# Will this change to a Trainium2 kernel pass its check?

The kernel runs 3 model parts in a row (qwen306, citri, f5) on the 8 cores of one Trainium2 chip. It is written with Tile and Bass and kept as a source tree under src/, which a build step joins into one file. The check builds it, runs it in the instruction-level simulator with the race detector on, and compares the outputs with a reference. The source before the change passes.

## The change

~~~diff
--- a/src/f5/attention.py
+++ b/src/f5/attention.py
@@ -64,32 +64,37 @@
     bias(1, ready[1], SCALE)
     rope(0)
     rope(1)
-    s.ends_at(bias(2, ready[2], 1.0), f["rsA"])
-    s.pe.need(biased[2])
-    turned = s.pe(turn_blocks(s, ar.bank16(5), [cols(f["qb"][:, 2, :], i) for i in range(QT)]))
-    s.act.need(turned)
-    v = s.act(nc.scalar.copy(f["V"][:].rearrange("p i n -> p (i n)"), ar.bank16(5)[:, 0:512]))
-    s.ends_at(v, f["qb"])
+    read = bias(2, ready[2], 1.0)
+    s.ends_at(read, f["rsA"])
     s.ends_at(out[1], f["t1"], f["t2"], f["turn"], f["cosT"], f["sinT"])
     s.ends_at(biased[2], f["bias"], f["qn"])
-    return out[1], v
+    def values():
+        s.pe.need(biased[2])
+        turned = s.pe(turn_blocks(s, ar.bank16(5), [cols(f["qb"][:, 2, :], i) for i in range(QT)]))
+        s.act.need(turned)
+        v = s.act(nc.scalar.copy(f["V"][:].rearrange("p i n -> p (i n)"), ar.bank16(5)[:, 0:512]))
+        s.ends_at(v, f["qb"])
+        return v
+    return out[1], read, values
 def attention(k):
     nc, f = k.nc, k.f
     with Section(k, "f5_attention") as s:
-        ready = qkv(k, s)
+        rotated, read, values = qkv(k, s)
+        ready = [rotated]
         def scores(u, acc):
             i, h = u // 2, 64 * (u % 2)
-            s.pe.need(ready[u > 3])
+            s.pe.need(ready[-1])
             return nc.tensor.matmul(acc[:, 0:512], f["qkT"][h : h + 64, 0, 128 * i : 128 * i + 128], f["qkT"][h : h + 64, 1, :], start=True, stop=True)
         def collect(t, acc):
             for h in (0, 64):
                 dst = f["mS"][h : h + 64, 2 * t : 2 * t + 2, :].rearrange("p s t -> p (s t)")
                 m = s.act(nc.scalar.copy(dst, acc[h : h + 64, 2 * h : 2 * h + 128]))
             return m
-        room = lambda u: (k.arena.bank(u % 4), (a.exp.get(u - 4),))
+        room = lambda u: (k.arena.bank((0, 1, 3, 2)[u % 4]), (a.exp.get(u - 4), read if u == 3 else None))
         a = Attention(k, s, [QT] * QT, f, 0, scores, collect, room, dve_brings=lambda t: t % 2 == 0, idle=WARM["step"], depth=3)
-        for _ in a.run():
-            pass
+        for u in a.run():
+            if u == 0:
+                ready.append(values())
         s.ends_at(a.score[7], f["qkT"])
         s.ends_at(a.out[3], f["mS"])
         s.sp.need(a.out[3])
~~~

## Review

The change moves the turn of V and its copy behind the first yield of the attention run and swaps banks 2 and 3. The question here: how do the lines of src/f5/attention.py place banks, waits and tile ends before the change?

~~~text
$ cat -n src/f5/attention.py | sed -n '1,80p'
1	from concourse import mybir
2	from src.common.attend import Attention
3	from src.common.mm import blocks, chain, cols, turn_blocks
4	from src.common.norm import spread_rstd
5	from src.common.order import Section
6	from src.common.warm import warm
7	from src.f5.setup import scale_weights
8	from src.f5.config import EPS, KT, QT, SCALE, WARM, source
9	ALU, ACT = mybir.AluOpType, mybir.ActivationFunctionType
10	def centre(k):
11	    nc, f, ar = k.nc, k.f, k.arena
12	    with Section(k, "f5_centre") as s:
13	        for i in range(2):
14	            three = slice(3 * i, 3 * i + 3)
15	            m = s.dve(nc.vector.scalar_tensor_tensor(out=f[f"hS{i}"][:], in0=ar.bank(2)[:, 0:64].unsqueeze(1).to_broadcast([128, 3, 64]), scalar=-1.0, in1=k.t["y1T"][:, three, 0:64], op0=ALU.mult, op1=ALU.add))
16	            s.ends_at(m, f[f"hS{i}"])
17	        s.ends_at(m, ar.psum[1], k.t["y1T"])
18	def norm(k):
19	    nc, f, ar = k.nc, k.f, k.arena
20	    with Section(k, "f5_norm") as s:
21	        sq = [s.act(nc.scalar.activation(f["sq"][:, 3 * i : 3 * i + 3, :], f[f"hS{i}"][:], ACT.Square)) for i in range(2)]
22	        wide, m = spread_rstd(k, s, [f["sq"][:, i % 6, :] for i in range(KT)], [sq[i % 6 // 3] for i in range(KT)], 64, 1.0, EPS, 7, f["rs"], f["dg"], WARM["power"], 4)
23	        warm(k, s, WARM["norm"], 4)
24	        s.act.need(m)
25	        m = s.act(nc.scalar.copy(f["rsS"][:], wide))
26	        s.ends_at(m, f["rsS"], f["sq"], ar.psum[3], f["hS0"], f["hS1"])
27	        marks = [s.dve(nc.vector.tensor_scalar(out=f["xb"][:, i, :], in0=k.t["y1T"][:, source(i), 0:64], scalar1=f["mb"][:, i : i + 1], scalar2=None, op0=ALU.add)) for i in range(KT)]
28	        s.ends_at(marks[-1], f["xb"], f["mb"], k.t["y1T"])
29	        scale_weights(k, s)
30	def qkv(k, s):
31	    nc, f, c, ar = k.nc, k.f, k.consts, k.arena
32	    item, loaded = k.stream.use(s, "fqkv")
33	    warm(k, s, WARM["gather"], 5)
34	    s.pe.need(loaded)
35	    rstd = f["rsA"][:].rearrange("p r t -> p (r t)")
36	    biased, out = [], []
37	    def project(j, half):
38	        pairs = [(cols(blocks(item.t, KT)[:, 3 * half + kk, :], j), f[f"hA{half}"][:, :, kk, :]) for kk in range(3)]
39	        return chain(s, ar.bank(j), pairs, first=half == 0, more=half == 0)
40	    def bias(j, m, scale):
41	        s.dve.need(m)
42	        n = s.dve(nc.vector.tensor_tensor(out=f["qn"][:, j, :], in0=ar.bank(j), in1=rstd, op=ALU.mult))
43	        s.act.need(n)
44	        biased.append(s.act(nc.scalar.activation(f["qb"][:, j, :], f["qn"][:, j, :], ACT.Identity, bias=f["bias"][:, j : j + 1], scale=scale)))
45	        return n
46	    def rope(j):
47	        s.pe.need(biased[j])
48	        m = s.pe(nc.tensor.matmul(ar.bank(3 + j), f["turn"][:], f["qb"][:, j, :], start=True, stop=True))
49	        s.dve.need(biased[j])
50	        a = s.dve(nc.vector.tensor_tensor(out=f["t1"][:, j, :], in0=f["qb"][:, j, :], in1=f["cosT"][:], op=ALU.mult))
51	        s.dve.need(m)
52	        b = s.dve(nc.vector.tensor_tensor(out=f["t2"][:, j, :], in0=ar.bank(3 + j), in1=f["sinT"][:], op=ALU.mult))
53	        s.dve.need(a, b)
54	        out.append(s.dve(nc.vector.tensor_tensor(out=f["qkT"][:, j, :], in0=f["t1"][:, j, :], in1=f["t2"][:, j, :], op=ALU.add)))
55	    first = [project(j, 0) for j in range(3)][-1]
56	    s.ends_at(s.pe(first), f["hA0"])
57	    ready = [s.pe(project(j, 1)) for j in range(2)]
58	    s.sp.need(ready[0])
59	    k.stream.pump(s, "fdown1")
60	    ready.append(s.pe(project(2, 1)))
61	    k.stream.free(s, "fqkv", ready[2])
62	    s.ends_at(ready[2], f["hA1"])
63	    bias(0, ready[0], 1.0)
64	    bias(1, ready[1], SCALE)
65	    rope(0)
66	    rope(1)
67	    s.ends_at(bias(2, ready[2], 1.0), f["rsA"])
68	    s.pe.need(biased[2])
69	    turned = s.pe(turn_blocks(s, ar.bank16(5), [cols(f["qb"][:, 2, :], i) for i in range(QT)]))
70	    s.act.need(turned)
71	    v = s.act(nc.scalar.copy(f["V"][:].rearrange("p i n -> p (i n)"), ar.bank16(5)[:, 0:512]))
72	    s.ends_at(v, f["qb"])
73	    s.ends_at(out[1], f["t1"], f["t2"], f["turn"], f["cosT"], f["sinT"])
74	    s.ends_at(biased[2], f["bias"], f["qn"])
75	    return out[1], v
76	def attention(k):
77	    nc, f = k.nc, k.f
78	    with Section(k, "f5_attention") as s:
79	        ready = qkv(k, s)
80	        def scores(u, acc):
~~~

This search asks where the class Attention, the arena banks and bank16 are defined and used, and where turn_blocks is defined, over the whole of src/.

~~~text
$ grep -rnE 'class |def bank|bank16|def turn_blocks|Attention\(|arena\.bank' src
src/citri/mix.py:18:    return k.arena.bank(i % 3)[:, at : at + n]
src/citri/output.py:11:        turned = s.pe(turn_blocks(s, ar.bank16(6), [t["y1T"][:, i, :] for i in range(CT)]))
src/citri/output.py:17:        m = s.act(nc.scalar.copy(t["y1all"][0:88, 0], ar.bank16(6)[0:88, 0:768]))
src/qwen306/mlp.py:56:            m = chain(s, cols(k.arena.bank(bank), m8 - c0), pairs, [ready[kk // 4] for kk in range(HT)])
src/qwen306/mlp.py:117:            m = turn_blocks(s, cols(ar.bank16(0), kk), [q["y0T"][:, kk, :]])
src/qwen306/mlp.py:120:        out = s.act(nc.scalar.copy(q["y0n"][:], ar.bank16(0)))
src/qwen306/attention.py:15:class Woven:
src/qwen306/attention.py:41:            self.a = a = Attention(k, s, [i + 1 for i in ORDER], q, 64, self.scores, self.collect, self.room, lambda u: u < 2 * EARLY or 7 in x.ev_r, lambda t: t in (3, 5))
src/qwen306/qkv.py:8:class Qkv:
src/qwen306/qkv.py:36:        bank = self.k.arena.bank16(TURN_X[i % 2])
src/qwen306/qkv.py:67:        k, s, gain = self.k, self.s, self.k.arena.bank(5)[:, 0:256]
src/qwen306/qkv.py:85:        acc, r = self.k.arena.bank(PROJECT[i % 3]), self.ssh[:, i, :]
src/qwen306/qkv.py:102:        acc = self.k.arena.bank(PROJECT[i % 3])
src/qwen306/qkv.py:124:        bank = self.k.arena.bank16(TURN_HEADS)[:, 0:384]
src/qwen306/oproj.py:16:    turned = s.pe(turn_blocks(s, ar.bank16(4), [cols(q["xo"], kk) for kk in range(KT)]))
src/qwen306/oproj.py:19:    return s.act(nc.scalar.copy(q["xoT"][:].rearrange("p k n -> p (k n)"), ar.bank16(4)))
src/common/mm.py:11:def turn_blocks(s, bank, sources):
src/common/norm.py:11:    sums = k.arena.bank(bank)[0 : squares[0].shape[1], 0:1]
src/common/norm.py:29:    wide = k.arena.bank(bank)[:, 0:n]
src/common/warm.py:5:            m = k.nc.tensor.matmul(k.arena.bank(bank), cols[:, 0:128], cols, start=True, stop=True)
src/common/kit.py:7:class Kit:
src/common/arena.py:8:class Arena:
src/common/arena.py:26:    def bank(self, i):
src/common/arena.py:28:    def bank16(self, i):
src/common/stream.py:4:class Item:
src/common/stream.py:8:class Stream:
src/common/order.py:2:class Mark(NamedTuple):
src/common/order.py:5:class Lane:
src/common/order.py:17:class Section:
src/common/consts.py:5:class Consts:
src/common/consts.py:48:        t = self.kit.arena.bank16(bank)[:, 0:n]
src/common/exchange.py:9:class Group:
src/common/attend.py:3:class Attention:
src/common/attend.py:29:            bank = self.k.arena.bank16(4 + b // 4)
src/common/attend.py:45:            dst, src = self.probT[:, t % 2, 256 * b : 256 * end], self.k.arena.bank16(4 + b // 4)[:, 0 : 256 * (end - b)]
src/common/attend.py:48:        s, acc = self.s, self.k.arena.bank(6)[:, 0:256]
src/common/softmax.py:3:class RowStats:
src/build.py:43:class Module:
src/build.py:112:            self.edit(n.lineno, line.index(n.name.encode(), line.index(b"class " if isinstance(n, ast.ClassDef) else b"def ", n.col_offset) + 4), n.name, self.prefix + n.name)
src/f5/mlp.py:53:            rows = ar.bank16(part)[0:64, 0:WIDE]
(50 lines in all)
~~~

The first lines showed rotations using banks 3 and 4, the V turn using bank 5 and two return marks. The search put Attention in src/common/attend.py, where line 29 and line 45 use bank16 4 + b // 4. The question here: in which order does its run issue scores, turns and the values product, and when does it yield?

~~~text
$ cat -n src/common/attend.py | sed -n '1,80p'
1	from src.common.softmax import RowStats, exp_rows, normalize
2	from src.common.warm import warm
3	class Attention:
4	    def __init__(self, k, s, keys, tensors, stats, scores, collect, room=None, ahead=lambda u: True, dve_brings=lambda t: False, idle=0, depth=1):
5	        self.k, self.s, self.keys = k, s, keys
6	        self.prob = tensors["prob0"], tensors["prob1"]
7	        self.probT, self.v, self.stat = (tensors[n] for n in ("probT", "V", "stat"))
8	        self.emit, self.collect, self.room, self.ahead, self.dve_brings, self.idle = scores, collect, room or self.pairs, ahead, dve_brings, idle
9	        self.resumed, self.depth = False, depth
10	        self.rows = RowStats(self.stat[:, stats:], 2 * len(keys))
11	        self.score, self.exp, self.norm, self.turned, self.back, self.mixed, self.out, self.acc, self.chunks = ({} for _ in range(9))
12	    def p(self, u):
13	        return self.prob[u // 2 % 2][:, u % 2, 0 : 128 * self.keys[u // 2]]
14	    def pairs(self, u):
15	        return self.k.arena.psum[u % 2], (self.exp.get(u - 2),)
16	    def scores(self, u):
17	        self.acc[u], ready = self.room(u)
18	        self.s.pe.need(*ready)
19	        self.score[u] = self.s.pe(self.emit(u, self.acc[u]))
20	    def softmax(self, u):
21	        acc = self.acc[u][:, 0 : 128 * self.keys[u // 2]]
22	        self.exp[u] = exp_rows(self.k, self.s, self.rows, u, acc, self.p(u), self.score.get(u), self.turned.get(u // 2 - 2))
23	    def normalize(self, t):
24	        self.norm[t] = normalize(self.k, self.s, self.rows, 2 * t, [self.p(2 * t), self.p(2 * t + 1)], [self.exp.get(2 * t), self.exp.get(2 * t + 1)])
25	    def turn(self, t):
26	        s, chunks = self.s, []
27	        s.pe.need(self.norm.get(t))
28	        for b in range(0, self.keys[t], 4):
29	            bank = self.k.arena.bank16(4 + b // 4)
30	            s.pe.need(*(self.back[o][b // 4] for o in (t - 1, t - 2) if o in self.back and len(self.back[o]) > b // 4))
31	            for kt in range(b, min(b + 4, self.keys[t])):
32	                for h in range(2):
33	                    at = 256 * (kt - b) + 128 * h
34	                    m = self.k.nc.tensor.transpose(bank[:, at : at + 128], self.prob[t % 2][:, h, 128 * kt : 128 * kt + 128], self.k.consts.ident[:])
35	            chunks.append(s.pe(m))
36	        warm(self.k, s, self.idle, 7)
37	        self.turned[t], self.chunks[t] = chunks[-1], chunks
38	    def bring(self, t):
39	        nc, s, self.back[t] = self.k.nc, self.s, []
40	        for b in range(0, self.keys[t], 4):
41	            on_dve = b == 0 and (self.dve_brings(t) or t > len(self.keys) - 3)
42	            mover = s.dve if on_dve else s.act
43	            mover.need(self.chunks[t][b // 4] if t in self.chunks else None, self.mixed.get(t - 2))
44	            end = min(b + 4, self.keys[t])
45	            dst, src = self.probT[:, t % 2, 256 * b : 256 * end], self.k.arena.bank16(4 + b // 4)[:, 0 : 256 * (end - b)]
46	            self.back[t].append(mover(nc.vector.tensor_copy(dst, src) if on_dve else nc.scalar.copy(dst, src)))
47	    def values(self, t):
48	        s, acc = self.s, self.k.arena.bank(6)[:, 0:256]
49	        s.pe.need(self.out.get(t - 1))
50	        for kt in range(self.keys[t]):
51	            s.pe.need(self.back[t][kt // 4] if t in self.back else None)
52	            m = self.k.nc.tensor.matmul(acc, self.v[:, kt, :], self.probT[:, t % 2, 256 * kt : 256 * kt + 256], start=kt == 0, stop=kt == self.keys[t] - 1)
53	        self.mixed[t] = s.pe(m)
54	        warm(self.k, s, self.idle, 7)
55	        s.act.need(self.mixed[t])
56	        self.out[t] = self.collect(t, acc)
57	    def behind(self, t, h):
58	        if t > 0:
59	            self.turn(t - 1) if h else self.normalize(t - 1)
60	        if t > 1:
61	            self.values(t - 2) if h else self.bring(t - 2)
62	    def run(self):
63	        n = len(self.keys)
64	        for u in range(2 * n):
65	            for v in range(u, u + 1 + self.depth):
66	                if v < 2 * n and v not in self.acc and (v == u or self.ahead(v)):
67	                    self.scores(v)
68	            self.softmax(u)
69	            self.behind(u // 2, u % 2)
70	            yield u
71	        self.normalize(n - 1)
72	        self.bring(n - 2)
73	        self.turn(n - 1)
74	        self.bring(n - 1)
75	        self.values(n - 2)
76	        self.values(n - 1)
77	        last = n - 1
78	        self.lists(self.turned[last], *self.prob, self.k.consts.ident)
79	        self.lists(self.mixed[last], self.probT, self.v, self.k.arena.psum[2])
80	        self.lists(self.norm[last], self.stat)
~~~

The range of src/f5/attention.py read so far stopped at the head of scores on line 80. The question here: what do the remaining lines of attention do after the run, and which marks do they pass on?

~~~text
$ cat -n src/f5/attention.py | sed -n '76,130p'
76	def attention(k):
77	    nc, f = k.nc, k.f
78	    with Section(k, "f5_attention") as s:
79	        ready = qkv(k, s)
80	        def scores(u, acc):
81	            i, h = u // 2, 64 * (u % 2)
82	            s.pe.need(ready[u > 3])
83	            return nc.tensor.matmul(acc[:, 0:512], f["qkT"][h : h + 64, 0, 128 * i : 128 * i + 128], f["qkT"][h : h + 64, 1, :], start=True, stop=True)
84	        def collect(t, acc):
85	            for h in (0, 64):
86	                dst = f["mS"][h : h + 64, 2 * t : 2 * t + 2, :].rearrange("p s t -> p (s t)")
87	                m = s.act(nc.scalar.copy(dst, acc[h : h + 64, 2 * h : 2 * h + 128]))
88	            return m
89	        room = lambda u: (k.arena.bank(u % 4), (a.exp.get(u - 4),))
90	        a = Attention(k, s, [QT] * QT, f, 0, scores, collect, room, dve_brings=lambda t: t % 2 == 0, idle=WARM["step"], depth=3)
91	        for _ in a.run():
92	            pass
93	        s.ends_at(a.score[7], f["qkT"])
94	        s.ends_at(a.out[3], f["mS"])
95	        s.sp.need(a.out[3])
96	        k.stream.pump(s, "fdown3")
~~~

The search showed Mark, Lane and Section in src/common/order.py. The question here: how does a need become an order or a wait, how is None treated, and what does ends_at record?

~~~text
$ cat -n src/common/order.py | sed -n '1,80p'
1	from typing import NamedTuple
2	class Mark(NamedTuple):
3	    lane: object
4	    n: int
5	class Lane:
6	    def __init__(self, engine, sem):
7	        self.engine, self.sem, self.n, self.seen = engine, sem, 0, {}
8	    def __call__(self, inst):
9	        inst.then_inc(self.sem, 1)
10	        self.n += 1
11	        return Mark(self, self.n)
12	    def need(self, *marks):
13	        for m in marks:
14	            if m is not None and self.seen.get(m.lane, 0) < m.n:
15	                self.engine.wait_ge(m.lane.sem, m.n)
16	                self.seen[m.lane] = m.n
17	class Section:
18	    def __init__(self, kit, name):
19	        self.kit, self.name, nc = kit, name, kit.nc
20	        self.pe = Lane(nc.tensor, kit.sems["pe"])
21	        self.act = Lane(nc.scalar, kit.sems["act"])
22	        self.dve = Lane(nc.vector, kit.sems["dve"])
23	        self.pool = Lane(nc.gpsimd, kit.sems["pool"])
24	        self.sp = Lane(nc.sync, kit.sems["sp"])
25	        self.dmas, self.ends, self.done = {}, {}, {}
26	    def __enter__(self):
27	        self.guard = self.kit.tc.tile_critical(name=self.name, done=self.done)
28	        self.guard.__enter__()
29	        return self
30	    def dma(self, sem, out, in_, engine=None):
31	        lane = self.dmas.setdefault(id(sem), Lane(None, sem))
32	        (engine or self.kit.nc.sync).dma_start(out=out, in_=in_).then_inc(sem, 16)
33	        lane.n += 16
34	        return Mark(lane, lane.n)
35	    def ends_at(self, mark, *tensors):
36	        for t in tensors:
37	            self.ends[id(t)] = (t, mark)
38	    def __exit__(self, *exc):
39	        if exc[0] is None:
40	            for t, mark in self.ends.values():
41	                self.done.setdefault((mark.lane.sem, mark.n), []).append(t[:])
42	            for lane in (self.pe, self.act, self.dve, self.pool, self.sp, *self.dmas.values()):
43	                if lane.n:
44	                    self.done.setdefault((lane.sem, lane.n), [])
45	        return self.guard.__exit__(*exc)
~~~

The search showed bank and bank16 at lines 26 and 28 of src/common/arena.py. The question here: which PSUM tensors lie behind banks 0 to 7 and how are SBUF tiles placed?

~~~text
$ cat -n src/common/arena.py | sed -n '1,70p'
1	from concourse import mybir
2	BF16, F32 = mybir.dt.bfloat16, mybir.dt.float32
3	P = 128
4	RING = 126 * 1024
5	KEEP = RING
6	WORK = KEEP + 8192
7	TOTAL = 207 * 1024
8	class Arena:
9	    def __init__(self, nc, stack):
10	        self.nc = nc
11	        self.base = (nc.sbuf_base + 31) // 32 * 32
12	        stack.enter_context(nc.sbuf_tensor("arena", [P, TOTAL], mybir.dt.uint8))
13	        self.placed = {}
14	        self.warm = self.at("warm", [P, 512], BF16, KEEP + 4480)
15	        self.psum = [nc.alloc_psum_tensor(f"pair{i}", [P, 1024], F32) for i in range(4)]
16	    def at(self, name, shape, dtype, offset):
17	        size = 4 if dtype == F32 else 2
18	        for n in shape[1:]:
19	            size *= n
20	        assert offset + size <= TOTAL, (name, offset, size)
21	        t = self.nc.alloc_sbuf_tensor_at(name, list(shape), dtype, offset=self.base + offset)
22	        self.placed[name] = t
23	        return t
24	    def plan(self, table, prefix, base=WORK):
25	        return {n: self.at(f"{prefix}_{n}", shape, dtype, base + off) for n, (off, shape, dtype) in table.items()}
26	    def bank(self, i):
27	        return self.psum[i // 2][:, (i % 2) * 512 : (i % 2 + 1) * 512]
28	    def bank16(self, i):
29	        return self.bank(i).bitcast(BF16)
~~~

The run emits scores 0 to 3 and softmax(0) before it yields 0, so the copy into V now stands behind the first exp. Hazards so far: bank 2 at u 3, bank 3 at u 2, bytes of qb and V against tiles that the first softmax writes, the counts, and queue cycles. The lines of src/common/attend.py ended at the list for stat on line 80. The question here: on which marks do the score banks of the first two PSUM pairs end?

~~~text
$ cat -n src/common/attend.py | sed -n '77,100p'
77	        last = n - 1
78	        self.lists(self.turned[last], *self.prob, self.k.consts.ident)
79	        self.lists(self.mixed[last], self.probT, self.v, self.k.arena.psum[2])
80	        self.lists(self.norm[last], self.stat)
81	        self.lists(self.exp[2 * last + 1], *self.k.arena.psum[0:2])
82	        self.lists(self.out[last], self.k.arena.psum[3])
83	    def lists(self, mark, *tensors):
84	        self.s.ends_at(mark, *tensors)
85	    def pause(self, u):
86	        p, psum = u // 2, self.k.arena.psum
87	        self.lists(self.exp[u], self.prob[p % 2], self.stat, psum[u % 2])
88	        self.lists(self.turned[p - 1], self.prob[(p - 1) % 2], psum[2], self.k.consts.ident)
89	        self.lists(self.score[u + 1], psum[(u + 1) % 2])
90	        self.lists(self.mixed[p - 2], self.probT, self.v)
91	        self.lists(self.out[p - 2], psum[3])
92	    def resume(self, s):
93	        self.s, self.resumed = s, True
94	        for marks in (self.score, self.exp, self.norm, self.turned, self.back, self.mixed, self.out, self.chunks):
95	            marks.clear()
~~~

The search showed RowStats in src/common/softmax.py and attend.py imports exp_rows and normalize from it. The question here: on which engines do these run, and what does each wait for?

~~~text
$ cat -n src/common/softmax.py | sed -n '1,60p'
1	from concourse import mybir
2	ALU, ACT, AX = mybir.AluOpType, mybir.ActivationFunctionType, mybir.AxisListType
3	class RowStats:
4	    def __init__(self, ap, n):
5	        self.nm, self.total, self.rinv = (ap[:, n * i : n * i + n] for i in range(3))
6	def exp_rows(k, s, st, u, scores, p, written, p_free):
7	    col = lambda ap: ap[:, u : u + 1]
8	    s.dve.need(written)
9	    m = s.dve(k.nc.vector.tensor_reduce(out=col(st.nm), in_=scores, axis=AX.X, op=ALU.max, negate=True))
10	    s.act.need(m, p_free)
11	    return s.act(k.nc.scalar.activation(p, scores, ACT.Exp, bias=col(st.nm), accum_out=col(st.total)))
12	def normalize(k, s, st, u, blocks, ready):
13	    nc, n = k.nc, len(blocks)
14	    s.dve.need(*ready)
15	    m = s.dve(nc.vector.reciprocal(out=st.rinv[:, u : u + n], in_=st.total[:, u : u + n]))
16	    s.dve.need(m)
17	    for j, p in enumerate(blocks):
18	        m = s.dve(nc.vector.tensor_scalar(out=p, in0=p, scalar1=st.rinv[:, u + j : u + j + 1], scalar2=None, op0=ALU.mult))
19	    return m
~~~

The search showed a matmul in src/common/warm.py at line 5 that writes a bank given by number. The question here: does a warm matmul carry any wait, and which operands does it read?

~~~text
$ cat -n src/common/warm.py | sed -n '1,15p'
1	def warm(k, s, n, bank):
2	    if n:
3	        cols = k.arena.warm[:]
4	        for _ in range(n):
5	            m = k.nc.tensor.matmul(k.arena.bank(bank), cols[:, 0:128], cols, start=True, stop=True)
6	        s.ends_at(s.pe(m), k.arena.warm, k.arena.psum[bank // 2])
~~~

The Section code showed that ends_at keeps one mark per tensor. Line 6 of warm.py lists the warm bank's PSUM pair under a PE mark, while lists in attend.py can overwrite it. This search asks where the f tiles prob0, prob1, probT, V, stat, qb, qkT and mS are placed or named in the f5 folder.

~~~text
$ grep -rnE '"(prob0|prob1|probT|V|stat|qb|qn|qkT|mS|rsA|t1|t2|turn)"|prob0|plan\(' src/f5
src/f5/setup.py:11:    a = s.pool(nc.gpsimd.memset(f["turn"][:], 0.0))
src/f5/setup.py:15:        half = f["turn"][:].rearrange("p (i e) -> p i e", e=2)[:, :, odd]
src/f5/setup.py:26:    s.ends_at(turn, f["turn"])
src/f5/plan.py:4:    "turn": (5504, [P, P], BF16),
src/f5/plan.py:28:    "rsA": (2048, [P, 8, 64], F32),
src/f5/plan.py:30:    "qn": (36864, [P, 3, 512], F32),
src/f5/plan.py:31:    "qb": (16384, [P, 3, 512], BF16),
src/f5/plan.py:32:    "t1": (59392, [P, 2, 512], BF16),
src/f5/plan.py:33:    "t2": (61440, [P, 2, 512], BF16),
src/f5/plan.py:34:    "qkT": (63488, [P, 2, 512], BF16),
src/f5/plan.py:35:    "V": (65536, [P, 4, 128], BF16),
src/f5/plan.py:38:    "probT": (24576, [P, 2, 1024], BF16),
src/f5/plan.py:39:    "stat": (28672, [P, 32], F32),
src/f5/plan.py:40:    "mS": (28800, [P, 8, 64], BF16),
src/f5/attention.py:35:    rstd = f["rsA"][:].rearrange("p r t -> p (r t)")
src/f5/attention.py:42:        n = s.dve(nc.vector.tensor_tensor(out=f["qn"][:, j, :], in0=ar.bank(j), in1=rstd, op=ALU.mult))
src/f5/attention.py:44:        biased.append(s.act(nc.scalar.activation(f["qb"][:, j, :], f["qn"][:, j, :], ACT.Identity, bias=f["bias"][:, j : j + 1], scale=scale)))
src/f5/attention.py:48:        m = s.pe(nc.tensor.matmul(ar.bank(3 + j), f["turn"][:], f["qb"][:, j, :], start=True, stop=True))
src/f5/attention.py:50:        a = s.dve(nc.vector.tensor_tensor(out=f["t1"][:, j, :], in0=f["qb"][:, j, :], in1=f["cosT"][:], op=ALU.mult))
src/f5/attention.py:52:        b = s.dve(nc.vector.tensor_tensor(out=f["t2"][:, j, :], in0=ar.bank(3 + j), in1=f["sinT"][:], op=ALU.mult))
src/f5/attention.py:54:        out.append(s.dve(nc.vector.tensor_tensor(out=f["qkT"][:, j, :], in0=f["t1"][:, j, :], in1=f["t2"][:, j, :], op=ALU.add)))
src/f5/attention.py:67:    s.ends_at(bias(2, ready[2], 1.0), f["rsA"])
src/f5/attention.py:69:    turned = s.pe(turn_blocks(s, ar.bank16(5), [cols(f["qb"][:, 2, :], i) for i in range(QT)]))
src/f5/attention.py:71:    v = s.act(nc.scalar.copy(f["V"][:].rearrange("p i n -> p (i n)"), ar.bank16(5)[:, 0:512]))
src/f5/attention.py:72:    s.ends_at(v, f["qb"])
src/f5/attention.py:73:    s.ends_at(out[1], f["t1"], f["t2"], f["turn"], f["cosT"], f["sinT"])
src/f5/attention.py:74:    s.ends_at(biased[2], f["bias"], f["qn"])
src/f5/attention.py:83:            return nc.tensor.matmul(acc[:, 0:512], f["qkT"][h : h + 64, 0, 128 * i : 128 * i + 128], f["qkT"][h : h + 64, 1, :], start=True, stop=True)
src/f5/attention.py:86:                dst = f["mS"][h : h + 64, 2 * t : 2 * t + 2, :].rearrange("p s t -> p (s t)")
src/f5/attention.py:93:        s.ends_at(a.score[7], f["qkT"])
src/f5/attention.py:94:        s.ends_at(a.out[3], f["mS"])
~~~

The search put the table in src/f5/plan.py but left prob0 and prob1 unseen. softmax.py showed that exp_rows reduces on DVE, then makes ACT wait for that and for p_free. The question here: at which offsets do prob0, prob1, stat and qb[:, 2] lie?

~~~text
$ cat -n src/f5/plan.py | sed -n '1,80p'
1	from src.common.arena import BF16, F32, P
2	from src.f5.config import PARTS, WIDE
3	KEPT = {
4	    "turn": (5504, [P, P], BF16),
5	    "cosT": (6144, [P, 512], BF16),
6	    "sinT": (7168, [P, 512], BF16),
7	}
8	TABLE = {
9	    "cnat": (74240, [P, 2, 4, 32], BF16),
10	    "c32": (66048, [32, 2, 512], BF16),
11	    "spread": (68096, [32, P], BF16),
12	    "th": (58880, [P, 8], F32),
13	    "sc16": (58912, [P, 8], BF16),
14	    "modS": (58944, [P, 6], F32),
15	    "mod": (58976, [P, 48], F32),
16	    "mod1": (59168, [P, 16], F32),
17	    "mb": (59232, [P, 16], F32),
18	    "bias": (59296, [P, 3], F32),
19	    "rs": (59328, [P, 1], F32),
20	    "sh16": (59360, [P, 8], BF16),
21	    "wt": (59392, [P, 384], F32),
22	    "xb": (0, [P, 8, 64], F32),
23	    "cen": (2048, [P, 8, 64], F32),
24	    "nrm": (4096, [P, 8, 64], F32),
25	    "sq": (6144, [P, 8, 64], BF16),
26	    **{f"hS{i}": (7168 + 384 * i, [P, 3, 64], BF16) for i in range(2)},
27	    "rsS": (7936, [P, 64], F32),
28	    "rsA": (2048, [P, 8, 64], F32),
29	    **{f"hA{i}": (22880 + 3072 * i, [P, 8, 3, 64], BF16) for i in range(2)},
30	    "qn": (36864, [P, 3, 512], F32),
31	    "qb": (16384, [P, 3, 512], BF16),
32	    "t1": (59392, [P, 2, 512], BF16),
33	    "t2": (61440, [P, 2, 512], BF16),
34	    "qkT": (63488, [P, 2, 512], BF16),
35	    "V": (65536, [P, 4, 128], BF16),
36	    "dg": (70912, [P, 64], F32),
37	    **{f"prob{i}": (20480 + 2048 * i, [P, 2, 512], BF16) for i in range(2)},
38	    "probT": (24576, [P, 2, 1024], BF16),
39	    "stat": (28672, [P, 32], F32),
40	    "mS": (28800, [P, 8, 64], BF16),
41	    "mA": (29824, [P, 8, 64], BF16),
42	    "x2": (30848, [P, 8, 64], F32),
43	    "h2": (66816, [P, 8, 64], BF16),
44	    "hid": (67840, [P, 16, 64], BF16),
45	    "y2T": (69888, [P, 8, 64], BF16),
46	    "x16": (71168, [P, 8, 64], BF16),
47	    **{f"y2all{i}": (36864 + 4096 * i, [64, 8, WIDE], BF16) for i in range(PARTS)},
48	}
49	def loads(ins):
50	    def cut(k, a=0, b=None):
51	        return lambda t: t[:].rearrange("p (k n) -> p k n", k=k)[:, :, a:b]
52	    def rows(w):
53	        return w.rearrange("(k p) n -> p k n", p=P)
54	    out = [(f"fmod{j}", 3072, [(cut(4), rows(ins["f5_w_mod"][512 * j : 512 * (j + 1), :]))]) for j in range(2)]
55	    out.append(("fqkv", 3072, [(cut(8, 128 * j, 128 * (j + 1)), rows(ins[f"f5_w_{n}"])) for j, n in enumerate("qkv")]))
56	    out += [(f"fwo{j}", 4096, [(cut(4), rows(ins["f5_w_o"][512 * j : 512 * (j + 1), :]))]) for j in range(2)]
57	    out += [(f"fup{j}", 4096, [(cut(8), rows(ins["f5_w_up"][:, 512 * j : 512 * (j + 1)]))]) for j in range(4)]
58	    out += [(f"fdown{j}", 4096, [(cut(4), rows(ins["f5_w_down"][512 * j : 512 * (j + 1), :]))]) for j in range(4)]
59	    return out
~~~

qb covers 16384 plus 3 x 512 x 2 = 3072, up to 19456; prob0 starts at 20480, so the first exp does not touch qb. V covers 65536 to 66560, stat starts at 28672. The even and odd scores read rows 0 to 63 and 64 to 127 of qkT; scores 0 to 7 use banks 0, 1, 3, 2, 0, 1, 3, 2.

## Verdict

1. The change emits the V transposes and copy after scores 0 to 3 and exp 0, and swaps score banks 2 and 3.
2. Bank 2: the V transposes, which wait for biased[2], are no longer ahead of score 3. In the change, room gives read, the DVE mark of bias(2) (attention.py 42), the reader of bank 2. Bank 3: rope(0) writes it, line 52 reads it, and out[1] is a later DVE mark that scores needs.
3. Bank 5: turn(0) uses bank 4 (attend.py 29). V uses bank 5, whose gather warm matmuls stand earlier on PE.
4. V: score 4 (emitted at u 1) needs ready[-1], the mark from values(), on PE. attend.py values(0) comes later on PE, so V is written first.
5. SBUF: qb ends at 19456 and prob0 starts at 20480 (plan.py 31, 37). stat at 28672 lies in hA1, but rope's wait on DVE for a later PE mark (attention.py 51) covers ready[2], hA1's last reader, before the first reduce; ACT follows that reduce.
6. Cycle, the heaviest risk: score 3 waits for read, which precedes reduce 0 on DVE. exp 0 needs score 0; the V copy needs the transposes, which need biased[2], ahead of exp 0 on ACT. No cycle.
7. Counts: each engine lane increments in its queue's order and waits use the returned marks. Ends: exp[7], mixed[3] and v still cover their tiles.

Forecast: passes.

## The check

~~~text
tile_stack_qwen306_citri_f5.py: 34 modules, 1765 lines
Relative error of output 0 in the simulator: 3.079e-03
Relative error of output 1 in the simulator: 3.588e-03
Relative error of output 2 in the simulator: 4.451e-03
1 passed
~~~

## What the pass rests on

The check passed with relative errors of the three outputs between 3.0e-03 and 4.5e-03, so the verdict held but its cause is untested. The question here: does the run fail with a race when score 3 loses its wait for read, the mark of the DVE reader of bank 2?

The mark read is the DVE tensor_tensor of bias(2), which reads bank 2 into qn. Score 3 writes bank 2 on PE. The other wait ahead of score 3 is rotated, the DVE mark out[1], which comes before read on the DVE queue. The V transposes, which wait for biased[2], now stand after score 3. Without read in room, nothing on PE orders the score 3 matmul behind the DVE read of bank 2, so the race detector should report a PE write against a DVE read there.

~~~diff
--- a/src/f5/attention.py
+++ b/src/f5/attention.py
@@ -90,7 +90,7 @@
                 dst = f["mS"][h : h + 64, 2 * t : 2 * t + 2, :].rearrange("p s t -> p (s t)")
                 m = s.act(nc.scalar.copy(dst, acc[h : h + 64, 2 * h : 2 * h + 128]))
             return m
-        room = lambda u: (k.arena.bank((0, 1, 3, 2)[u % 4]), (a.exp.get(u - 4), read if u == 3 else None))
+        room = lambda u: (k.arena.bank((0, 1, 3, 2)[u % 4]), (a.exp.get(u - 4),))
         a = Attention(k, s, [QT] * QT, f, 0, scores, collect, room, dve_brings=lambda t: t % 2 == 0, idle=WARM["step"], depth=3)
         for u in a.run():
             if u == 0:
~~~

The build should succeed and the simulator should raise a PsumBankConflict on PSUM bank 2 (pair1, first half) between the score 3 matmul on PE and the DVE tensor_tensor of bias(2) at line 42.

~~~text
tile_stack_qwen306_citri_f5.py: 34 modules, 1765 lines
E   concourse.bass_interp.WorkerRaceCondition: Worker process crashed during simulation: 3 (exit code 1), 4 (exit code 1), 5 (exit code 1), 6 (exit code 1), 7 (exit code 1), 8 (exit code 1)
E   Worker 3 raised bass_rust.PsumBankConflict: PSUM bank conflict (core 2): PE WRITE(pair1) and the earlier DVE READ(pair1) both use PSUM bank 2, partitions 0-31, and nothing orders them: the earlier instruction is DVE instruction #390 and engine PE is only synchronized with DVE instructions through #389. Two engines may not access one 2048-byte PSUM bank within the same 32-partition quadrant at the same time, reads included and whether or not their bytes overlap (here partitions 0-127 on DVE and 0-127 on PE): the bank is one single-ported RAM per partition and the hardware does not arbitrate. On trn2 the NEFF runs to completion and NRT reports TRAINIUM_NC_ERROR_TYPE_PSUM_COLLISION (NRT_EXEC_COMPLETED_WITH_ERR, code 1004), a colliding read can return corrupted data and a colliding Activation or DVE write is mostly dropped; measured for every pairing of a PE write, an Activation read or write and a DVE read or write in one block, clean across quadrants and across banks. Order the two with a semaphore wait, or put them on different banks. (neuron-cc's scheduler fences such pairs, in a
E   Prior Instruction I-7194 : DVE TensorTensor out=[dt.float32@timed_kernel/f_qn_221_set+1024:[[1536, 128], [1, 512]]] in=[dt.float32@pair1_set:[[1024, 128], [1, 512]], dt.float32@timed_kernel/f_rsA_218_set:[[512, 128], [1, 512]]] op=AluOpType.mult  update:S[lane_dve]++1 layer=timed_kernel
E   Current Instruction I-7201 :  PE Matmult out=[dt.float32@pair1_set:[[1024, 128], [1, 512]]] in=[dt.bfloat16@timed_kernel/f_qkT_225_set+66048:[[1024, 64], [1, 512]], dt.bfloat16@timed_kernel/f_qkT_225_set+65664:[[1024, 64], [1, 128]]] start_tensor_calc=True stop_tensor_calc=True tile_size=(64, 128) tile_position=(64, 0)  update:S[lane_pe]++1 layer=timed_kernel
E   Prior READ AP: PhysicalAccessPattern(ap=[[1024, 128], [1, 512]], offset=0, dtype=dt.float32, dynamic_ap_info=None, memref='pair1', memsetref='pair1_set', shape_register=None, bass_ap=None)
E   Current WRITE AP: PhysicalAccessPattern(ap=[[1024, 128], [1, 512]], offset=0, dtype=dt.float32, dynamic_ap_info=None, memref='pair1', memsetref='pair1_set', shape_register=None, bass_ap=None)
E   Prior Instruction Traceback:
E     File "test_sim_stack_qwen306_citri_f5.py", line 1161, in test_tile_stack_qwen306_citri_f5
E       _rtest()
E     File "test_sim_stack_qwen306_citri_f5.py", line 867, in test_tile_stack_qwen306_citri_f5
E       _ret = tile_stack_qwen306_citri_f5_kernel(tc, ins, outs)
E     File "src/main.py:12, in tile_stack_qwen306_citri_f5_kernel
E       schedule__run(common_kit__Kit(tc, ins, outs, stack))
E     File "src/schedule.py:33, in schedule__run
E       schedule__f5(k)
E     File "src/schedule.py:77, in schedule__f5
E       f5_attention__attention(k)
E     File "src/f5/attention.py:82, in f5_attention__attention
E       rotated, read, values = f5_attention__qkv(k, s)
E     File "src/f5/attention.py:67, in f5_attention__qkv
E       read = bias(2, ready[2], 1.0)
E     File "src/f5/attention.py:42, in bias
E       n = s.dve(nc.vector.tensor_tensor(out=f["qn"][:, j, :], in0=ar.bank(j), in1=rstd, op=f5_attention__ALU.mult))
E   Current Instruction Traceback:
E     File "test_sim_stack_qwen306_citri_f5.py", line 1161, in test_tile_stack_qwen306_citri_f5
E       _rtest()
E     File "test_sim_stack_qwen306_citri_f5.py", line 867, in test_tile_stack_qwen306_citri_f5
E       _ret = tile_stack_qwen306_citri_f5_kernel(tc, ins, outs)
E     File "src/main.py:12, in tile_stack_qwen306_citri_f5_kernel
E       schedule__run(common_kit__Kit(tc, ins, outs, stack))
E     File "src/schedule.py:33, in schedule__run
E       schedule__f5(k)
E     File "src/schedule.py:77, in schedule__f5
E       f5_attention__attention(k)
E     File "src/f5/attention.py:95, in f5_attention__attention
E       for u in a.run():
E     File "src/common/attend.py:67, in run
E       self.scores(v)
E     File "src/common/attend.py:19, in scores
E       self.score[u] = self.s.pe(self.emit(u, self.acc[u]))
E     File "src/f5/attention.py:87, in scores
E       return nc.tensor.matmul(acc[:, 0:512], f["qkT"][h : h + 64, 0, 128 * i : 128 * i + 128], f["qkT"][h : h + 64, 1, :], start=True, stop=True)
E   (The other workers' errors are in this exception's `raised`, and on stderr.)
1 failed
~~~

## Why

In src/f5/attention.py the change moves the V transposes, and with them PE's wait for biased[2], behind scores 0 to 3. Score 3 now writes bank 2, and room gives it read, the lane_dve mark of the tensor_tensor in bias(2), which reads that bank. The changed kernel passed. With read taken out of room, the run failed with PsumBankConflict on bank 2: PE was synchronized with DVE through #389, while the read was #390. No run isolates bank 3, V or the SBUF tiles.

In these runs, the kernel held where PE's first score into bank 2 stood behind a wait that reached bias(2)'s DVE read, through biased[2] before the change or read after it, and failed where PE's wait stopped one DVE instruction short.

Read before the verdict: src/f5/attention.py:1-80, src/common/attend.py:1-80, src/f5/attention.py:76-130, src/common/order.py:1-80, src/common/arena.py:1-70, src/common/attend.py:77-100, src/common/softmax.py:1-60, src/common/warm.py:1-15, src/f5/plan.py:1-80.
